# Will this change to a Trainium2 kernel pass its check?

The kernel runs 3 model parts in a row (falcon3, mt5d, qwen306) on the 8 cores of one Trainium2 chip. It is written with Tile and Bass and kept as a source tree under src/, which a build step joins into one file. The check builds it, runs it in the instruction-level simulator with the race detector on, and compares the outputs with a reference. The source before the change passes.

## The change

~~~diff
--- a/src/falcon3/output.py
+++ b/src/falcon3/output.py
@@ -10,14 +10,14 @@
     exchange.open(env, f"y0g_{b.name}", f"f_y0all_{b.name}")
     yield 0, 7.0
     exchange.spread(env, f"y0s_{b.name}", sb[f"f_y_{b.name}"][:].rearrange("p r f -> p (r f)"))
-    env.weaver.signal(f"y0s_{b.name}", 6.0)
+    env.weaver.signal(f"y0s_{b.name}", 12.0)
     yield f"y0s_{b.name}"
     yield "bank:2"
     own = sb[f"f_y0_{b.name}"]
     y = sum8(env, sb[f"f_yall_{b.name}"], 128, 2 * b.n, 2, "y0")
     nc.vector.tensor_copy(own[:], y[:])
     exchange.gather(env, f"y0g_{b.name}", own[:])
-    env.weaver.signal(f"y0g_{b.name}", 8.0)
+    env.weaver.signal(f"y0g_{b.name}", 12.0)
     yield cost(8, 2 * b.n), 1.5
 def store(env, b):
     nc, sb = env.nc, env.sb
--- a/src/qwen306/plan.py
+++ b/src/qwen306/plan.py
@@ -46,9 +46,9 @@
 def loads(env):
     add, ins = env.stream.add, env.ins
     for i in range(4):
-        add(f"q_kn{i}", cache(ins["qwen306_k_past"])[:, i * 4 : i * 4 + 4], "burst0")
+        add(f"q_kn{i}", cache(ins["qwen306_k_past"])[:, i * 4 : i * 4 + 4], f"burst{i // 2}")
     for buf, name in (("q_wq", "w_q"), ("q_wk", "w_k"), ("q_wv", "w_v")):
-        add(buf, tiles(ins, name), "burst0")
+        add(buf, tiles(ins, name), "burst1")
     for i in range(4):
         add(f"q_v{i}", cache(ins["qwen306_v_past"])[:, i * 4 : i * 4 + 4], "burst1")
     add("q_wo", tiles(ins, "w_o"), "burst1")
--- a/src/schedule.py
+++ b/src/schedule.py
@@ -62,11 +62,11 @@
         ("rest", m_tasks.add_part(env, 1, 5)),
         ("down_a1", ffn.down_part(env, a, 1, lambda env: env.weaver.signal("shares_a"))),
         ("down_b1", ffn.down_part(env, b, 1, lambda env: env.weaver.signal("shares_b"))),
-        ("reduce_a", output.reduce(env, a, "sent:m0_s")),
+        ("reduce_a", output.reduce(env, a, "m1_s")),
         ("qwen306", q_tasks.chain(env, 6)),
         ("memory", memory.task(env, 2)),
         ("keys", keys(env)),
-        ("reduce_b", output.reduce(env, b, "sent:m0_w")),
+        ("reduce_b", output.reduce(env, b, "sent:m1_w")),
         ("store_a", output.store(env, a)),
         ("store_b", output.store(env, b)),
     ], URGENT, (18.0, 46.0))
~~~

## Review

The diff moves two q_kn loads and the q_wq, q_wk, q_wv loads from burst0 to burst1, and changes signals and the reduce arguments. Where do the burst names, q_kn, q_wq and the stream's add appear in src/?

~~~text
$ grep -rnE 'burst|q_kn|q_wq|q_wk|q_wv|stream\.|Stream' src
src/schedule.py:39:    yield "loaded:q_kn0"
src/qwen306/plan.py:7:        Buf("q_wq", [128, c.K, 256], BF16),
src/qwen306/plan.py:8:        Buf("q_wk", [128, c.K, 128], BF16),
src/qwen306/plan.py:9:        Buf("q_wv", [128, c.K, 128], BF16),
src/qwen306/plan.py:13:        w += [Buf(f"q_kn{i}", [128, 4, c.ST, 128], BF16), Buf(f"q_v{i}", [128, 4, c.ST, 128], BF16)]
src/qwen306/plan.py:47:    add, ins = env.stream.add, env.ins
src/qwen306/plan.py:49:        add(f"q_kn{i}", cache(ins["qwen306_k_past"])[:, i * 4 : i * 4 + 4], "burst0")
src/qwen306/plan.py:50:    for buf, name in (("q_wq", "w_q"), ("q_wk", "w_k"), ("q_wv", "w_v")):
src/qwen306/plan.py:51:        add(buf, tiles(ins, name), "burst0")
src/qwen306/plan.py:53:        add(f"q_v{i}", cache(ins["qwen306_v_past"])[:, i * 4 : i * 4 + 4], "burst1")
src/qwen306/plan.py:54:    add("q_wo", tiles(ins, "w_o"), "burst1")
src/qwen306/plan.py:56:        add(f"q_wg{i}", tiles(ins, "w_gate")[:, i * 4 : i * 4 + 4, :], "burst2")
src/qwen306/plan.py:57:        add(f"q_wu{i}", tiles(ins, "w_up")[:, i * 4 : i * 4 + 4, :], "burst2")
src/qwen306/plan.py:59:        add(f"q_wd{i}", tiles(ins, "w_down")[:, :, i * 512 : i * 512 + 512], "burst2")
src/qwen306/attention.py:17:    yield "loaded:q_wv"
src/qwen306/attention.py:19:    for i, (w, at) in enumerate((("q_wq", 0), ("q_wq", 128), ("q_wk", 0))):
src/qwen306/attention.py:21:    mm_group(nc, ps[0:16, 128:256], [(sb["q_h"][:, k, :], sb["q_wv"][:, k, :]) for k in range(c.K)])
src/qwen306/cache.py:27:        yield f"loaded:q_kn{b // 4}"
src/qwen306/cache.py:30:        kn, kT = sb[f"q_kn{b // 4}"], sb[f"q_kT{b // 8}"]
src/qwen306/tasks.py:15:    env.stream.wait_for("m_yall_s")
src/qwen306/tasks.py:16:    env.stream.open("burst2")
src/common/stream.py:5:class Stream:
src/common/env.py:6:from src.common.stream import Stream
src/common/env.py:12:        self.stream = Stream(self)
src/common/env.py:40:    plan = place(bufs, recorder.spans, clock, recorder.lent, env.stream.loaded)
src/mt5d/plan.py:53:    add, ins = env.stream.add, env.ins
src/mt5d/plan.py:66:        add(buf, tiles(name), "burst0")
src/mt5d/plan.py:68:    add, ins = env.stream.add, env.ins
src/mt5d/attention.py:97:            env.stream.wait_for(arrived)
src/mt5d/attention.py:98:        for gate in (("cross", "burst0"), ("burst1",))[b.split]:
src/mt5d/attention.py:99:            env.stream.open(gate)
src/falcon3/plan.py:61:    ins, add = env.ins, env.stream.add
src/falcon3/plan.py:88:        env.stream.issue(f"f_x{i}", part, env.nc.scalar if i % 2 else env.nc.sync)
src/falcon3/tasks.py:9:    env.stream.open("x")
src/falcon3/tasks.py:16:    env.stream.open("window")
src/falcon3/tasks.py:17:    env.stream.trickle("between", 2)
src/falcon3/tasks.py:18:    env.stream.trickle("between2", 2)
src/falcon3/tasks.py:66:        env.stream.wait_for("f_xall0")
src/falcon3/tasks.py:68:            env.stream.open(gate)
~~~

The grep placed q_kn waits at src/qwen306/cache.py:27 and src/schedule.py:39, and the opening of burst0 and burst1 at src/mt5d/attention.py:97-99. How does Stream in src/common/stream.py queue, issue, open and wait for a gate?

~~~text
$ cat -n src/common/stream.py | sed -n '1,75p'
1	RING = 14
2	RATE = 0.28e6
3	LATENCY = 2.5
4	PAUSE = 2.0
5	class Stream:
6	    def __init__(self, env):
7	        self.env, self.waiting, self.count, self.free_at, self.loaded = env, [], 0, 0.0, set()
8	        self.ring = [env.tc.alloc_semaphore(f"stream{i}") for i in range(RING)]
9	        self.slow = [env.tc.alloc_semaphore(f"trickle{i}") for i in range(2)]
10	    def add(self, name, source, gate="start"):
11	        self.waiting.append((name, source, gate))
12	    def open(self, gate):
13	        for name, source, g in self.waiting:
14	            if g == gate:
15	                self.issue(name, source)
16	        self.waiting = [w for w in self.waiting if w[2] != gate]
17	    def trickle(self, gate, abreast=1):
18	        self.ring, ring = self.slow[:abreast], self.ring
19	        self.open(gate)
20	        self.ring = ring
21	    def wait_for(self, name):
22	        sync = self.env.nc.sync
23	        sync.keepalive_nop([sync.lower_ap(self.env.sb[name][:])])
24	    def wait_sent(self, name):
25	        sync = self.env.nc.sync
26	        sync.clobber_nop([sync.lower_ap(self.env.sb[name][:])])
27	    def issue(self, name, source, queue=None):
28	        env = self.env
29	        self.loaded.add(name)
30	        sem = self.ring[self.count % len(self.ring)]
31	        self.count += 1
32	        tile = env.sb[name]
33	        with env.tc.tile_critical(done={(sem, 16): [tile]}):
34	            (queue or env.nc.sync).dma_start(out=tile[:], in_=source).then_inc(sem, 16)
35	        pause = 0 if len(self.ring) > 2 else PAUSE / len(self.ring)
36	        self.free_at = max(self.free_at, env.weaver.now) + env.sizes[name] * 128 / RATE + pause
37	        env.weaver.events[f"loaded:{name}"] = self.free_at + LATENCY
~~~

Stream.issue takes ring semaphore count modulo the length of the ring in use (14 outside trickle), and open walks the waiting list in insertion order, so moving loads to another gate can change when they are issued and the times of their loaded events. At src/mt5d/attention.py:97-99, when do burst0 and burst1 open, and what wait stands between?

~~~text
$ cat -n src/mt5d/attention.py | sed -n '50,125p'
50	        starts, of = (0, 0, n), (0, 1, 1)
51	    for h, (tile, at) in enumerate(c.HEADS):
52	        _, row, rows = b.rows[h]
53	        q, lo, hi = env.sb[f"m_q_{b.name}"][at : at + 64, tile, 0:rows], starts[h], starts[h] + n
54	        cuts = [lo] + [x for x in (512, 1024) if lo < x < hi] + [hi]
55	        for x, y in zip(cuts, cuts[1:]):
56	            out = views[of[h]][row : row + rows, x:y]
57	            env.nc.tensor.matmul(out, lhsT=q, rhs=keys[at : at + 64, tile, x - lo : y - lo], start=True, stop=True)
58	    return [views[of[s]][:, starts[s] : starts[s] + n] for s in range(b.slots)]
59	def mixed(env, b, i, p, v, banks):
60	    nc, sb = env.nc, env.sb
61	    n, ptb = len(v), sb[f"m_pt_{b.name}"]
62	    for slot in range(b.slots):
63	        pt = env.ps.tile([128, n, 128], BF16, banks[slot % 2], "pt")
64	        engine, copy = ((nc.vector, nc.vector.tensor_copy), (nc.scalar, nc.scalar.copy))[slot % 2]
65	        def fill():
66	            for k in range(n):
67	                last = transpose(env, pt[:, k, 0 : b.width], p[:, slot, k * 128 : (k + 1) * 128], rows=b.width)
68	            return last
69	        def empty():
70	            return copy(ptb[:, slot * n : slot * n + n, :], pt[:, :, 0 : b.width])
71	        env.pipeline.run(engine, pt, [p, sb["ident"]], [ptb], fill, empty)
72	        yield 0.05 + 0.06 * n, 0
73	    yield 0, 0.3 + 0.07 * n
74	    mix = env.ps.tile([128, 3, 128], F32, banks[2], "mix")
75	    for h, (tile, _) in enumerate(c.HEADS):
76	        if b.slots == 1 and h == 1:
77	            continue
78	        slot, row, rows = b.rows[h]
79	        cols = slice(0, 128) if b.slots == 1 and h == 0 else slice(row, row + rows)
80	        at = c.TILES[tile]
81	        pairs = [(v[k][:, at : at + 128], ptb[:, slot * n + k, cols]) for k in range(n)]
82	        mm_group(nc, mix[:, h, 0 : cols.stop - cols.start], pairs)
83	    out = sb[f"m_mix{i}_{b.name}"]
84	    second = mix[64:128, 0, 64 : 64 + b.w] if b.slots == 1 else mix[64:128, 1, 0 : b.w]
85	    nc.vector.tensor_copy(out[0:64, 0, :], mix[0:64, 0, 0 : b.w])
86	    nc.scalar.copy(out[64:128, 0, :], second)
87	    nc.vector.tensor_copy(out[64:128, 1, :], mix[64:128, 2, 0 : b.w])
88	    exchange.gather(env, f"m{i}_{b.name}", out[:].rearrange("p m t -> p (m t)"))
89	    env.weaver.signal(f"m{i}_{b.name}", 6.0 if b.split else 4.0)
90	    env.weaver.signal(f"sent:m{i}_{b.name}")
91	    yield cost(3 * n, b.w), 0
92	def projected(env, b, i, w, x, out, banks):
93	    nc, sb = env.nc, env.sb
94	    yield f"m{i}_{b.name}"
95	    if i == 0:
96	        for arrived in (("m_restgot", "m_mixall0_s"), ("m_mixall1_s", "m_mixall0_w"))[b.split]:
97	            env.stream.wait_for(arrived)
98	        for gate in (("cross", "burst0"), ("burst1",))[b.split]:
99	            env.stream.open(gate)
100	    mix = sb[f"m_mixall{i}_{b.name}"][:].rearrange("p (g h) (m t) -> p g m h t", h=2, m=2)
101	    halves = 2 if b.split else 1
102	    for j, (lo, hi) in enumerate(b.groups):
103	        y = env.ps.tile([128, hi - lo, b.n], F32, banks[j], "o")
104	        for d in range(lo, hi):
105	            cols = slice(d * 128, (d + 1) * 128)
106	            target = y[:, d - lo, :].rearrange("p (h t) -> p h t", h=halves)
107	            mm_group(nc, target, [(sb[f"{w}{m}"][:, g, cols], mix[:, g, m, 0:halves]) for m in range(2) for g in range(c.G)])
108	            yield cost(8, b.n), 0
109	        nc.vector.tensor_tensor(out[:, lo:hi, :], y[:], x[:, lo:hi, :], ALU.add)
110	        squares(env, b, out[:, lo:hi, :], tiles=slice(lo, hi))
111	        nc.vector.tensor_copy(sb[f"m_h_{b.name}"][:, lo:hi, :], out[:, lo:hi, :])
112	    yield 0, 0.5 + 0.003 * b.n
113	def self_attention(env, b, banks):
114	    sb, s_ = env.sb, b.name
115	    exchange.open(env, f"m0_{s_}", f"m_mixall0_{s_}")
116	    yield "folded:m_wv"
117	    yield project_self(env, b, banks), 0.4
118	    parts = scores(env, b, sb[f"m_k_{s_}"], b.n, banks[:2])
119	    yield cost(3, b.n), 0.1
120	    neg, stat, p, mask = (sb[f"{name}_{s_}"] for name in ("m_neg", "m_stat", "m_ps", "m_mask"))
121	    window = env.ds((1 - env.half_dve) * b.w, b.n) if b.split else slice(0, b.n)
122	    work = [(p[:, i, 0 : b.n], part, stat[:, i, :], neg[:, i, :]) for i, part in enumerate(parts)]
123	    yield from masked_softmax(env, work, mask[:, window], b.n, sb[f"m_r_{s_}"][0 : b.width, :])
124	    yield from mixed(env, b, 0, p, [sb[f"m_v_{s_}"][:, i, :] for i in range(len(b.tiles))], banks)
125	    yield "loaded:m_wo1"
~~~

Burst0 opens in the block that is not split, behind keepalives on m_restgot and m_mixall0_s, and burst1 in the split block, behind keepalives on m_mixall1_s and m_mixall0_w. Hazards now open: loads not yet issued when read, ring semaphore reuse, SBUF overlap, Sync blocking, and reduce bank 2 order. From the diff's third hunk, what does src/schedule.py weave around reduce_a and reduce_b?

~~~text
$ cat -n src/schedule.py | sed -n '1,80p'
1	from src.common import consts, env as environment, exchange, gains
2	from src.falcon3 import config as f
3	from src.falcon3 import ffn, output
4	from src.falcon3 import plan as f_plan
5	from src.falcon3 import tasks as f_tasks
6	from src.mt5d import config as m
7	from src.mt5d import memory, prepare
8	from src.mt5d import plan as m_plan
9	from src.mt5d import tasks as m_tasks
10	from src.qwen306 import cache
11	from src.qwen306 import plan as q_plan
12	from src.qwen306 import tasks as q_tasks
13	URGENT = ("front", "project0", "hidden_a", "short", "whole", "qwen306")
14	DECLARED = ("f_mixall0", "f_mixall1", "f_xall0", "f_xall1")
15	def all_bufs():
16	    return consts.bufs() + gains.bufs() + f_plan.bufs() + m_plan.bufs() + q_plan.bufs()
17	def early(env):
18	    for b in m.BLOCKS.values():
19	        prepare.mask(env, b)
20	    cache.prepare(env)
21	def first_block(env):
22	    yield "hidden_a"
23	    exchange.open(env, "first", "m_firstall")
24	    open_part(env, 0)
25	    def send(env):
26	        m_tasks.send_first(env)
27	        m_tasks.send_part(env, 0)
28	    yield from ffn.down_part(env, f.BLOCKS[0], 0, send)
29	def second_block(env):
30	    yield "hidden_a"
31	    open_part(env, 1)
32	    yield from ffn.down_part(env, f.BLOCKS[1], 0, lambda env: m_tasks.send_part(env, 1))
33	def open_part(env, i):
34	    name, _ = m.PARTS[i]
35	    exchange.open(env, name, f"m_{name}all")
36	    exchange.open(env, f"got:{name}", f"m_{name}got")
37	def keys(env):
38	    yield "sent:m0_s"
39	    yield "loaded:q_kn0"
40	    cache.rope_matrix(env)
41	    yield from cache.keys(env, 2)
42	def play(env):
43	    m_plan.window_loads(env)
44	    f_plan.loads(env)
45	    m_plan.loads(env)
46	    q_plan.loads(env)
47	    a, b = f.BLOCKS
48	    env.weaver.run([
49	        ("front", f_tasks.front(env, early)),
50	        ("project0", f_tasks.project(env, 0)),
51	        ("hidden_a", ffn.hidden_part(env, a, 0)),
52	        ("project1", f_tasks.project(env, 1)),
53	        ("hidden_b", ffn.hidden_part(env, b, 0, grain=8)),
54	        ("hidden_a2", ffn.hidden_part(env, a, 1, grain=8)),
55	        ("hidden_b2", ffn.hidden_part(env, b, 1, grain=8)),
56	        ("fold", m_tasks.fold_gains(env)),
57	        ("down_a", first_block(env)),
58	        ("down_b", second_block(env)),
59	        ("whole", m_tasks.block(env, m.BLOCKS["w"], (0, 3, 1))),
60	        ("short", m_tasks.short(env, (6, 7, 6))),
61	        ("most", m_tasks.add_part(env, 0, 5)),
62	        ("rest", m_tasks.add_part(env, 1, 5)),
63	        ("down_a1", ffn.down_part(env, a, 1, lambda env: env.weaver.signal("shares_a"))),
64	        ("down_b1", ffn.down_part(env, b, 1, lambda env: env.weaver.signal("shares_b"))),
65	        ("reduce_a", output.reduce(env, a, "sent:m0_s")),
66	        ("qwen306", q_tasks.chain(env, 6)),
67	        ("memory", memory.task(env, 2)),
68	        ("keys", keys(env)),
69	        ("reduce_b", output.reduce(env, b, "sent:m0_w")),
70	        ("store_a", output.store(env, a)),
71	        ("store_b", output.store(env, b)),
72	    ], URGENT, (18.0, 46.0))
73	def run(tc, ins, outs):
74	    with tc.manual_schedule():
75	        environment.perform(tc, ins, outs, all_bufs(), DECLARED, play)
~~~

Lines 65 and 69 show reduce_a and reduce_b before the change, gated on sent:m0_s and sent:m0_w, which the diff replaces by m1_s and sent:m1_w; beside them stands the keys task, which starts after sent:m0_s and loaded:q_kn0. In src/qwen306/cache.py, whose line 27 waits for each q_kn, which banks and tiles does the keys task hold while waiting?

~~~text
$ cat -n src/qwen306/cache.py | sed -n '1,60p'
1	from concourse import mybir
2	from src.common import consts, gains
3	from src.common.arena import BF16
4	from src.common.pe import transpose
5	from src.qwen306 import config as c
6	ALU = mybir.AluOpType
7	def prepare(env):
8	    nc, sb = env.nc, env.sb
9	    rot = sb["q_rot"][:]
10	    consts.diagonal(nc, rot, 128, -1.0, ahead=-64)
11	    nc.gpsimd.affine_select(out=rot, in_=rot, pattern=[[-1, 128]], compare_op=ALU.not_equal, fill=1.0, base=64, channel_multiplier=1)
12	    nc.gpsimd.memset(sb["q_maskT"][:], 0.0)
13	    nc.gpsimd.affine_select(
14	        out=sb["q_maskT"][:], in_=sb["q_maskT"][:], pattern=[[-4, 4], [-1, 16], [0, 2]],
15	        compare_op=ALU.is_equal, fill=consts.OFF, base=0, channel_multiplier=1,
16	    )
17	    nc.gpsimd.memset(sb["q_qb"][:], 0.0)
18	    nc.gpsimd.memset(sb["q_qf"][:], 0.0)
19	def rope_matrix(env):
20	    nc, sb = env.nc, env.sb
21	    cos, sin = gains.of(env, "qwen306_cos"), gains.of(env, "qwen306_sin")
22	    nc.vector.tensor_scalar(sb["q_rot"][:], sb["q_rot"][:], sin, None, ALU.mult)
23	    nc.vector.scalar_tensor_tensor(sb["q_rope"][:], sb["ident32"][:], cos, sb["q_rot"][:], ALU.mult, ALU.add)
24	def keys(env, bank):
25	    nc, sb = env.nc, env.sb
26	    for b in range(0, c.B, 2):
27	        yield f"loaded:q_kn{b // 4}"
28	        yield f"bank:{bank}"
29	        ps = env.ps.tile([128, 2, c.ST, 128], BF16, bank, "kT")
30	        kn, kT = sb[f"q_kn{b // 4}"], sb[f"q_kT{b // 8}"]
31	        engine, copy = ((nc.vector, nc.vector.tensor_copy), (nc.scalar, nc.scalar.copy))[b // 2 % 2]
32	        def fill():
33	            for i in range(2):
34	                for s in range(c.ST):
35	                    last = transpose(env, ps[:, i, s, :], kn[:, b % 4 + i, s, :])
36	            return last
37	        def empty():
38	            return copy(kT[:, b % 8 : b % 8 + 2, :], ps[:].rearrange("p b s e -> p b (s e)"))
39	        env.pipeline.run(engine, ps, [kn, sb["ident"]], [kT], fill, empty)
40	        yield 8 * 0.07, 1.3
41	    env.weaver.signal("keys")
~~~

The first grep also placed the reader of q_wq, q_wk and q_wv at src/qwen306/attention.py:17-21. On which waits and in which order does that projection read the three weights that the diff moves to burst1?

~~~text
$ cat -n src/qwen306/attention.py | sed -n '1,60p'
1	from concourse import mybir
2	from src.common import gains
3	from src.common.arena import BF16, F32
4	from src.common.norm import begin_norm, inv_rms, norm
5	from src.common.pe import cost, mm_group, transpose
6	from src.common.softmax import softmax
7	from src.qwen306 import config as c
8	ALU = mybir.AluOpType
9	ACT = mybir.ActivationFunctionType
10	def normed(env, x, gain, bank):
11	    tmp = {name: env.sb["q_" + name][:] for name in ("sq", "xg", "r")}
12	    begin_norm(env, x, gains.of(env, gain), c.K, c.B, tmp)
13	    yield 0, 0.4
14	    yield from norm(env, env.sb["q_h"][:], c.K, c.B, c.D, tmp, bank)
15	def project(env, bank):
16	    nc, sb = env.nc, env.sb
17	    yield "loaded:q_wv"
18	    ps = env.ps.tile([128, 512], F32, bank, "qkv")
19	    for i, (w, at) in enumerate((("q_wq", 0), ("q_wq", 128), ("q_wk", 0))):
20	        mm_group(nc, ps[:, i * 16 : i * 16 + 16], [(sb[w][:, k, at : at + 128], sb["q_h"][:, k, :]) for k in range(c.K)])
21	    mm_group(nc, ps[0:16, 128:256], [(sb["q_h"][:, k, :], sb["q_wv"][:, k, :]) for k in range(c.K)])
22	    nc.scalar.activation(sb["q_sq3"][:], ps[:, 0:48], ACT.Square)
23	    nc.vector.tensor_copy(sb["q_vn"][:], ps[0:16, 128:256])
24	    yield cost(24, 16) + cost(8, 128), 0.4
25	    sums = env.ps.tile([128, 48], F32, bank + 1, "sums")
26	    nc.tensor.matmul(sums[:], lhsT=sb["ones32"][:], rhs=sb["q_sq3"][:], start=True, stop=True)
27	    r = sb["q_r3"]
28	    inv_rms(env, r[:], sums[:], c.HEAD)
29	    for name, cols in (("qwen306_g_qn", slice(0, 32)), ("qwen306_g_kn", slice(32, 48))):
30	        nc.vector.scalar_tensor_tensor(sb["q_qk"][:, cols], ps[:, cols], gains.of(env, name), r[:, cols], ALU.mult, ALU.mult)
31	    yield 0.3, 1.2
32	    turned = env.ps.tile([128, 48], F32, bank, "turned")
33	    nc.tensor.matmul(turned[:], lhsT=sb["q_rope"][:], rhs=sb["q_qk"][:], start=True, stop=True)
34	    blocks = sb["q_qb"][:].rearrange("p (c b) n -> p c b n", b=4)
35	    q = turned[:, 0:32].rearrange("p (g c b) -> p c b g", g=2, c=4)
36	    for b in range(4):
37	        nc.vector.tensor_scalar(blocks[:, :, b, 2 * b : 2 * b + 2], q[:, :, b, :], c.SCALE, None, ALU.mult)
38	    nc.scalar.copy(sb["q_kx"][:], turned[:, 32:48])
39	    full = sb["q_qf"][:, :, 0:8].rearrange("p c (b g) -> p c b g", g=2)
40	    nc.scalar.activation(full, q, ACT.Copy, scale=c.SCALE)
41	    yield 0.2, 1.2
42	def attend(env, bank):
43	    nc, sb = env.nc, env.sb
44	    s = env.ps.tile([128, 1024], F32, bank, "s")
45	    for b in range(c.B):
46	        rows = slice(b // 4 * 32, b // 4 * 32 + 32)
47	        nc.tensor.matmul(s[rows, 0 : c.PAST], lhsT=sb["q_qb"][:, b, :], rhs=sb[f"q_kT{b // 8}"][:, b % 8, :], start=b % 4 == 0, stop=b % 4 == 3)
48	    new = s[:, c.PAST : c.COLS]
49	    nc.tensor.matmul(new, lhsT=sb["q_qf"][:].rearrange("p c n -> p (c n)"), rhs=sb["q_kx"][:], start=True, stop=False)
50	    nc.tensor.matmul(new, lhsT=sb["q_maskT"][:], rhs=sb["ident"][0 : c.B, 0 : c.B], start=False, stop=True)
51	    yield 2.4, 0.2
52	    yield from softmax(env, [(sb["q_p"][:], s[:, 0 : c.COLS], sb["q_stat"][:])], c.COLS)
53	    yield "loaded:q_v3"
54	    pt = env.ps.tile([128, 5, 128], BF16, bank, "pt")
55	    for k in range(5):
56	        n = 128 if k < 4 else c.B
57	        transpose(env, pt[0:n, k, :], sb["q_p"][:, k * 128 : k * 128 + n])
58	    nc.vector.tensor_copy(sb["q_pt"][:, 0:2, :], pt[:, 0:2, :])
59	    nc.scalar.copy(sb["q_pt"][:, 2:4, :], pt[:, 2:4, :])
60	    nc.vector.tensor_copy(sb["q_pt"][0 : c.B, 4, :], pt[0 : c.B, 4, :])
~~~

Keys waits for a q_kn tile before each group of transposes and shares bank 2, and project reads q_wq and q_wk behind loaded:q_wv, then q_rope from cache.py:23 at line 33. From the first hunk, what do reduce and store in src/falcon3/output.py wait for and exchange?

~~~text
$ cat -n src/falcon3/output.py | sed -n '1,45p'
1	from src.common import exchange
2	from src.common.arena import BF16
3	from src.common.exchange import sum8
4	from src.common.pe import cost, transpose
5	def reduce(env, b, after):
6	    nc, sb = env.nc, env.sb
7	    yield f"shares_{b.name}"
8	    yield after
9	    exchange.open(env, f"y0s_{b.name}", f"f_yall_{b.name}")
10	    exchange.open(env, f"y0g_{b.name}", f"f_y0all_{b.name}")
11	    yield 0, 7.0
12	    exchange.spread(env, f"y0s_{b.name}", sb[f"f_y_{b.name}"][:].rearrange("p r f -> p (r f)"))
13	    env.weaver.signal(f"y0s_{b.name}", 6.0)
14	    yield f"y0s_{b.name}"
15	    yield "bank:2"
16	    own = sb[f"f_y0_{b.name}"]
17	    y = sum8(env, sb[f"f_yall_{b.name}"], 128, 2 * b.n, 2, "y0")
18	    nc.vector.tensor_copy(own[:], y[:])
19	    exchange.gather(env, f"y0g_{b.name}", own[:])
20	    env.weaver.signal(f"y0g_{b.name}", 8.0)
21	    yield cost(8, 2 * b.n), 1.5
22	def store(env, b):
23	    nc, sb = env.nc, env.sb
24	    yield f"y0g_{b.name}"
25	    got, out = sb[f"f_y0all_{b.name}"], sb[f"f_out_{b.name}"]
26	    tiles = got[:].rearrange("p r (m t) -> p (r m) t", m=2)
27	    for i in range(2):
28	        yield "bank:2"
29	        ps = env.ps.tile([b.n, 8, 128], BF16, 2, "nat")
30	        engine, copy = ((nc.vector, nc.vector.tensor_copy), (nc.scalar, nc.scalar.copy))[i]
31	        def fill():
32	            for k in range(8):
33	                last = transpose(env, ps[:, k, :], tiles[:, i * 8 + k, :])
34	            return last
35	        def empty():
36	            return copy(out[:, i * 1024 : (i + 1) * 1024], ps[:].rearrange("p k n -> p (k n)"))
37	        env.pipeline.run(engine, ps, [got, sb["ident"]], [out], fill, empty)
38	        yield 8 * 0.07, 2.8
39	    env.lend(out[:])
40	    nc.scalar.dma_start(out=env.outs[0][b.t0 : b.t0 + b.n, :], in_=out[:])
~~~

The printed lines leave the event signals, the bank waits and the chain of Qwen tasks unread. Which lines of src/ signal, yield or define them, and which line makes the chain wait for keys?

~~~text
$ grep -rnE 'signal\(|yield f?"|bank:|def (gather|spread|open|run|pick|place|wait|chain)|exchange\.(open|gather|spread)|wait_for|wait_sent' src
src/schedule.py:22:    yield "hidden_a"
src/schedule.py:23:    exchange.open(env, "first", "m_firstall")
src/schedule.py:30:    yield "hidden_a"
src/schedule.py:33:def open_part(env, i):
src/schedule.py:35:    exchange.open(env, name, f"m_{name}all")
src/schedule.py:36:    exchange.open(env, f"got:{name}", f"m_{name}got")
src/schedule.py:38:    yield "sent:m0_s"
src/schedule.py:39:    yield "loaded:q_kn0"
src/schedule.py:63:        ("down_a1", ffn.down_part(env, a, 1, lambda env: env.weaver.signal("shares_a"))),
src/schedule.py:64:        ("down_b1", ffn.down_part(env, b, 1, lambda env: env.weaver.signal("shares_b"))),
src/schedule.py:73:def run(tc, ins, outs):
src/qwen306/attention.py:17:    yield "loaded:q_wv"
src/qwen306/attention.py:53:    yield "loaded:q_v3"
src/qwen306/cache.py:27:        yield f"loaded:q_kn{b // 4}"
src/qwen306/cache.py:28:        yield f"bank:{bank}"
src/qwen306/cache.py:41:    env.weaver.signal("keys")
src/qwen306/blocks.py:16:    exchange.gather(env, f"q{i}", sb[f"q_send{i}"][:].rearrange("p k b -> p (k b)"))
src/qwen306/blocks.py:17:    env.weaver.signal(f"q{i}", 4.0)
src/qwen306/blocks.py:19:    yield f"q{i}"
src/qwen306/blocks.py:26:    yield "loaded:q_wu1"
src/qwen306/blocks.py:33:    yield "loaded:q_wd1"
src/qwen306/tasks.py:13:def chain(env, bank):
src/qwen306/tasks.py:14:    yield "m2_s"
src/qwen306/tasks.py:15:    env.stream.wait_for("m_yall_s")
src/qwen306/tasks.py:18:    exchange.open(env, "q0", "q_recv0")
src/qwen306/tasks.py:21:    yield "keys"
src/qwen306/tasks.py:23:    exchange.open(env, "q1", "q_recv1")
src/qwen306/tasks.py:24:    yield "loaded:q_wo"
src/common/arena.py:29:def place(bufs, spans, clock, lent, loaded):
src/common/stream.py:12:    def open(self, gate):
src/common/stream.py:21:    def wait_for(self, name):
src/common/stream.py:24:    def wait_sent(self, name):
src/common/weave.py:11:    def signal(self, name, delay=0.0):
src/common/weave.py:19:        if need is not None and need.startswith("bank:"):
src/common/weave.py:38:            if self.warm[0] <= self.now <= min(at - 0.5, self.warm[1]) and self.banks.get("bank:2", 0.0) <= self.now:
src/common/weave.py:50:    def run(self, tasks, urgent, warm_times):
src/common/weave.py:78:            if held is not None and held.startswith("bank:"):
src/common/exchange.py:9:    def open(self, name, dst):
src/common/exchange.py:25:def open(env, name, dst):
src/common/exchange.py:27:def gather(env, name, src):
(120 lines in all)
~~~

Reduce opens y0s and y0g after its gate, line 15 takes bank 2, and store follows y0g; the chain at src/qwen306/tasks.py:14-24 waits for m2_s, keys and loaded:q_wo, with its projection line not shown. How does src/common/exchange.py order opens, sends, counts and semaphores?

~~~text
$ cat -n src/common/exchange.py | sed -n '1,75p'
1	from src.common.arena import F32
2	GROUPS = [list(range(8))]
3	class Exchanges:
4	    def __init__(self, env, cc, declared):
5	        self.env, self.cc, self.declared, self.taken, self.live = env, cc, declared, 0, {}
6	    def sem(self):
7	        self.taken += 1
8	        return self.cc.sems[self.taken - 1]
9	    def open(self, name, dst):
10	        out, word = self.env.sb[dst][:], None
11	        if dst not in self.declared:
12	            word = self.sem()
13	            self.cc.shared_outs = (*self.cc.shared_outs, out)
14	            signal = self.cc.remote_sem_update_broadcast(word, release=[out])
15	            word = (word, signal.ins.remote_sem_inc())
16	        self.live[name] = (dst, word, self.sem())
17	    def send(self, name, src, how, pattern):
18	        dst, word, data = self.live.pop(name)
19	        self.env.lend(src)
20	        cc, out = self.cc, self.env.sb[dst][:]
21	        if word is not None:
22	            cc.wait_inc(*word, block_collective=True)
23	        inc = cc.remote_dma_broadcast_einops(out, src, remote_sem=data, **{how: pattern})
24	        cc.wait_inc(data, inc, acquire=[out])
25	def open(env, name, dst):
26	    env.exchanges.open(name, dst)
27	def gather(env, name, src):
28	    env.exchanges.send(name, src, "repeat", "R p f -> S p R f")
29	def spread(env, name, src):
30	    env.exchanges.send(name, src, "rearrange", "R p (S f) -> S p R f")
31	def sum8(env, recv, rows, cols, bank, name="sum"):
32	    ps = env.ps.tile([rows, cols], F32, bank, name)
33	    for r in range(8):
34	        env.nc.tensor.matmul(ps[:], lhsT=env.sb["ident"][0:rows, 0:rows], rhs=recv[:, r, :], start=r == 0, stop=r == 7)
35	    return ps
~~~

Grep placed signal, the bank waits and run in src/common/weave.py at lines 11, 19, 38, 50 and 78. How does the weaver choose between events, bank waits and urgent tasks, and can a never-signalled or later event stall it?

~~~text
$ cat -n src/common/weave.py | sed -n '1,80p'
1	from src.common.pe import warm
2	PATIENCE = 1.3
3	OP = 0.3
4	SMALL_OP = 0.22
5	SMALL = ("short", "qwen306")
6	class Weaver:
7	    def __init__(self, env, order=None):
8	        self.env, self.now, self.step, self.events, self.banks = env, 0.0, 0, {}, {}
9	        self.replay, self.order, self.log, self.born = order, [], [], 0
10	        self.free = {"vector": 0.0, "scalar": 0.0}
11	    def signal(self, name, delay=0.0):
12	        assert name not in self.events, name
13	        self.events[name] = None
14	        self._raised.append((name, delay))
15	    def spawn(self, generator):
16	        self._spawned.append(generator)
17	    def ready_at(self, task):
18	        at, need = task["at"], task["need"]
19	        if need is not None and need.startswith("bank:"):
20	            at = max(at, self.banks.get(need, 0.0))
21	        elif need is not None:
22	            when = self.events.get(need)
23	            at = float("inf") if when is None else max(at, when)
24	        return at
25	    def may_run(self, task, soon):
26	        return task["name"] in self.urgent or self.now + task["pe"] <= soon + PATIENCE
27	    def new(self, name, generator):
28	        self.born += 1
29	        return dict(id=self.born, name=name, gen=generator, at=self.now, need=None, pe=0.0)
30	    def choose(self, live):
31	        while True:
32	            soon = min((self.ready_at(t) for t in live if t["name"] in self.urgent), default=float("inf"))
33	            ready = [t for t in live if self.ready_at(t) <= self.now and self.may_run(t, soon)]
34	            if ready:
35	                return ready[0]
36	            at = min(self.ready_at(t) for t in live if self.ready_at(t) > self.now)
37	            assert at < float("inf"), f"tasks wait for ever: {[(t['name'], t['need']) for t in live]}"
38	            if self.warm[0] <= self.now <= min(at - 0.5, self.warm[1]) and self.banks.get("bank:2", 0.0) <= self.now:
39	                return None
40	            self.now = at
41	    def delay(self, task):
42	        if task["pe"] > 3.0:
43	            return 0.0
44	        late, op = 0.0, SMALL_OP if task["name"] in SMALL else OP
45	        for engine, count in self.env.counts(self.step).items():
46	            start = max(self.now, self.free[engine])
47	            self.free[engine] = start + count * op
48	            late = max(late, start - self.now)
49	        return late
50	    def run(self, tasks, urgent, warm_times):
51	        self.urgent, self.warm = urgent, warm_times
52	        live = [self.new(name, gen) for name, gen in tasks]
53	        while live:
54	            if self.replay:
55	                task = next((t for t in live if t["id"] == self.replay[len(self.order)]), None)
56	            else:
57	                task = self.choose(live)
58	            self.order.append(task and task["id"])
59	            if task is None:
60	                warm(self.env, 1, 2)
61	                self.now += 0.25
62	                continue
63	            self.advance(live, task)
64	    def advance(self, live, task):
65	        held, task["need"], self._raised, self._spawned = task["need"], None, [], []
66	        self.step += 1
67	        self.env.begin(self.step)
68	        begun = self.now
69	        said = next(task["gen"], None)
70	        done = said is None
71	        said = said or (0.0, 0.0)
72	        if isinstance(said, str):
73	            task["need"] = said
74	        else:
75	            self.now += said[0]
76	            task["pe"] = said[0]
77	            task["at"] = self.now + said[1] + self.delay(task)
78	            if held is not None and held.startswith("bank:"):
79	                self.banks[held] = task["at"]
80	        place = live.index(task)
~~~

Each open takes its own semaphore for the data, and one more for the word if the destination is not declared; a send with a word first makes a blocking wait for it. When it chooses a task, the weaver asserts if none is ready and none has a finite later time. From the first grep, env.py:40 passes spans, clock, lent and loaded to place. In src/common/arena.py, how does place keep later loads and longer-lived f_y tiles apart, and when does it run out?

~~~text
$ cat -n src/common/arena.py | sed -n '1,80p'
1	from concourse import mybir
2	SBUF_BYTES = 207 * 1024
3	BANK = 2048
4	F32, BF16 = mybir.dt.float32, mybir.dt.bfloat16
5	WIDTH = {F32: 4, BF16: 2}
6	class Buf:
7	    def __init__(self, name, shape, dtype):
8	        self.name, self.shape, self.dtype = name, list(shape), dtype
9	        size = WIDTH[dtype]
10	        for n in shape[1:]:
11	            size *= n
12	        self.bytes = -(-size // 32) * 32
13	        self.offset = self.first = self.last = self.since = self.until = self.margin = None
14	def solve(bufs, slack=0.0):
15	    placed = []
16	    def apart(a, b):
17	        first, then = (a, b) if a.last < b.first else (b, a)
18	        margin = first.margin if first.margin > 5 else first.margin * slack
19	        return first.last < then.first and first.until + margin <= then.since
20	    for b in sorted(bufs, key=lambda b: (-b.bytes, b.first)):
21	        at = 0
22	        for o in sorted((o for o in placed if not apart(o, b)), key=lambda o: o.offset):
23	            if at + b.bytes <= o.offset:
24	                break
25	            at = max(at, o.offset + o.bytes)
26	        b.offset = at
27	        placed.append(b)
28	    return max(b.offset + b.bytes for b in placed)
29	def place(bufs, spans, clock, lent, loaded):
30	    used = [b for b in bufs if b.name in spans]
31	    for b in used:
32	        b.first, b.last = spans[b.name]
33	        b.since, b.until = clock[b.first], clock[b.last]
34	        b.margin = 12.0 if b.name in lent else 3.0
35	        if b.name in loaded:
36	            b.margin = 0.0
37	    for slack in (1.5, 1.0, 0.6, 0.3, 0.0):
38	        if solve(used, slack) <= SBUF_BYTES:
39	            return {b.name: b for b in used}
40	    raise AssertionError(f"SBUF plan needs {solve(used)} of {SBUF_BYTES} bytes")
41	class Arena:
42	    def __init__(self, pool, plan):
43	        self.pool, self.plan, self.tiles = pool, plan, {}
44	    def __getitem__(self, name):
45	        if name not in self.tiles:
46	            b = self.plan[name]
47	            self.tiles[name] = self.pool.tile(b.shape, b.dtype, name=name, offset=b.offset)
48	        return self.tiles[name]
49	class Banks:
50	    def __init__(self, pool):
51	        self.pool, self.count = pool, 0
52	    def tile(self, shape, dtype, bank, name="ps"):
53	        self.count += 1
54	        return self.pool.tile(list(shape), dtype, name=f"{name}_{self.count}", offset=bank * BANK)
~~~

Place solves over recorded spans and falls back to slack 0.0, so overlap is excluded by span, but the real byte total was not shown. Stream.issue line 30 reuses each ring semaphore after 14 loads: do the docs say whether tile_critical's done semaphore waits for its earlier load before reuse?

~~~text
$ grep -rnE 'tile_critical|done=|done semaphore|[Rr]eus.*semaphore|semaphore.*reus' docs
(library or docs, not printed)
~~~

The docs grep pointed to docs/trainium-docs/programming-models/02-tile.md:147-149: done values count from section entry, so sections may share a semaphore, and Tile shares the ordering. The printed lines do not spell out a wait before reuse, and the SBUF total is unread, so both stay open at low weight. Does the changed kernel pass the check?

## Verdict

1. The change moves q_kn2, q_kn3, q_wq, q_wk and q_wv from burst0 to burst1, gates reduce_a and reduce_b on m1_s and sent:m1_w, and lengthens two signal delays.
2. Unwritten reads: stream.py:33-37 issues the load inside a critical section that names its tile and only then sets its loaded event. cache.py:27 waits per q_kn tile; attention.py:17 waits for q_wv, which plan.py:50-51 adds after q_wq and q_wk. These waits still hold with burst1.
3. Ring semaphores: plan.py keeps the insertion order of the moved loads. Line 30 reuses a semaphore after 14 loads. The Tile page says sections with done may share one and values count from entry. A wait before reuse is likely; its code was not read.
4. Exchanges: exchange.py:12-16 takes separate semaphores per open, and line 22 waits for the word before the send. A later reduce moves its opens and sends later, and with separate semaphores per open no count is shared.
5. Deadlock: mixed signals m1_s and sent:m1_w at lines 89-90 if called with i equal to 1, which is likely. Sync's keepalives at mt5d/attention.py:96-97 need m_mixall1_s sent earlier; that order is likely kept, but not proved.
6. Memory: arena.py:14-40 replans from the recorded spans. Longer f_y lives cost bytes while later loads free bytes. The total was not read; this risk weighs most, and the plan likely fits.

Forecast: passes.

## The check

~~~text
tile_stack_falcon3_mt5d_qwen306.py: 38 modules, 1764 lines
Relative error of output 0 in the simulator: 4.513e-03
Relative error of output 1 in the simulator: 7.306e-03
Relative error of output 2 in the simulator: 7.107e-03
1 passed
~~~

## What the pass rests on

The changed kernel passed, with relative errors 4.513e-03, 7.306e-03 and 7.107e-03. The first grep showed wait_for and open of burst2 at src/qwen306/tasks.py:15-16: in which order does the chain emit its projection, its wait for keys and attend?

~~~text
$ cat -n src/qwen306/tasks.py | sed -n '1,40p'
1	from concourse import mybir
2	from src.common import exchange
3	from src.common.exchange import sum8
4	from src.qwen306 import attention, blocks
5	from src.qwen306 import config as c
6	ALU = mybir.AluOpType
7	def take(env, bank):
8	    nc, sb = env.nc, env.sb
9	    total = sum8(env, sb["m_yall_s"], 128, 96, bank, "y1")[:].rearrange("p (k t) -> p k t", k=6)
10	    nc.vector.tensor_copy(sb["q_x"][:, 0:6, :], total)
11	    nc.scalar.copy(sb["q_x"][:, 6:8, :], total[:, 0:2, :])
12	    yield 0.5, 0.3
13	def chain(env, bank):
14	    yield "m2_s"
15	    env.stream.wait_for("m_yall_s")
16	    env.stream.open("burst2")
17	    yield from take(env, bank)
18	    exchange.open(env, "q0", "q_recv0")
19	    yield from attention.normed(env, env.sb["q_x"][:], "qwen306_g_a", bank)
20	    yield from attention.project(env, bank)
21	    yield "keys"
22	    yield from attention.attend(env, bank)
23	    exchange.open(env, "q1", "q_recv1")
24	    yield "loaded:q_wo"
25	    sb = env.sb
26	    def out_proj(k, d):
27	        return sb["q_wo"][:, k, d * 128 : d * 128 + 128]
28	    yield from blocks.shared_sum(env, 0, sb["q_x1"][:], out_proj, sb["q_mix"], c.G, sb["q_x"][:], bank)
29	    yield from blocks.ffn(env, bank)
30	    yield from blocks.output(env, bank)
~~~

The schedule names m_tasks.block and m_tasks.short for the tasks whole and short, and the burst openings in projected hang on their progress. In src/mt5d/tasks.py, in which order does whole emit its self and cross attention?

~~~text
$ cat -n src/mt5d/tasks.py | sed -n '1,80p'
1	from src.common import exchange, gains
2	from src.common.exchange import sum8
3	from src.common.norm import fold
4	from src.mt5d import attention, ffn, prepare
5	from src.mt5d import config as c
6	def send_first(env):
7	    y = env.sb["f_y_a"][:].rearrange("p r (m t) -> p (r m) t", m=2)
8	    out = env.sb["m_first"]
9	    env.nc.vector.tensor_copy(out[:].rearrange("p (k t) -> p k t", k=c.K), y[:, 0 : c.K, 0:16])
10	    exchange.gather(env, "first", out[:])
11	    env.weaver.signal("first", 8.0)
12	def send_part(env, i):
13	    name, n = c.PARTS[i]
14	    y = env.sb[("f_y_a", "f_y_b")[i]][:].rearrange("p r (m t) -> p (r m) t", m=2)[:, 0 : c.K, 0:n]
15	    out = env.sb[f"m_{name}"]
16	    for k in range(c.K):
17	        by_core = out[:].rearrange("p r (k t) -> p k r t", k=c.K)[:, k]
18	        (env.nc.gpsimd if k % 3 == 2 else env.nc.vector).tensor_copy(by_core, y[:, k, :].rearrange("p (r t) -> p r t", r=8))
19	    exchange.spread(env, name, out[:].rearrange("p r f -> p (r f)"))
20	    env.weaver.signal(name, 9.0)
21	def add_part(env, i, bank):
22	    name, n = c.PARTS[i]
23	    sb, own = env.sb, n // 8
24	    yield name
25	    total = sum8(env, sb[f"m_{name}all"], 128, c.K * own, bank, "x0")
26	    env.nc.vector.tensor_copy(sb[f"m_{name}own"][:].rearrange("p k t -> p (k t)"), total[:])
27	    exchange.gather(env, f"got:{name}", sb[f"m_{name}own"][:].rearrange("p k t -> p (k t)"))
28	    env.weaver.signal(f"got:{name}", 7.0)
29	    yield 0.5, 0.3
30	def fold_gains(env):
31	    for gain, weights in (("mt5d_g_a", ("m_wq", "m_wk", "m_wv")), ("mt5d_g_c", ("m_wcq",)), ("mt5d_g_m", ("m_wg", "m_wu"))):
32	        for w in weights:
33	            yield f"loaded:{w}"
34	            yield from fold(env, env.sb[w], gains.of(env, gain), c.K)
35	            env.weaver.signal(f"folded:{w}", 0.5)
36	def block(env, b, banks):
37	    yield "hidden_a"
38	    prepare.zeros(env, b)
39	    x0 = env.sb[b.x0]
40	    for i, (name, n) in enumerate(c.PARTS):
41	        yield f"got:{name}"
42	        out = x0[:, :, 128 * i : 128 * i + n].rearrange("p k (r t) -> p k r t", r=8)
43	        got = env.sb[f"m_{name}got"][:].rearrange("p r (k t) -> p k r t", k=c.K)
44	        for k in range(c.K):
45	            (env.nc.gpsimd if k % 3 == 2 else env.nc.vector).tensor_copy(out[:, k], got[:, k])
46	        cols = slice(128 * i, 128 * i + n)
47	        attention.squares(env, b, x0[:, :, cols], cols=cols)
48	        yield 0, 0.9
49	    yield from attention.self_attention(env, b, banks)
50	    yield from attention.cross_attention(env, b, banks)
51	    exchange.open(env, f"m2_{b.name}", f"m_yall_{b.name}")
52	    yield from ffn.shares(env, b, banks)
53	    yield from ffn.output(env, b, banks)
54	def short(env, banks):
55	    sb, b = env.sb, c.BLOCKS["s"]
56	    yield "hidden_a"
57	    prepare.zeros(env, b)
58	    yield "first"
59	    total = sum8(env, sb["m_firstall"], 128, 96, banks[0], "x0")
60	    env.nc.vector.tensor_copy(sb["m_x0_s"][:].rearrange("p k t -> p (k t)"), total[:])
61	    attention.squares(env, b, total[:].rearrange("p (k t) -> p k t", k=c.K))
62	    yield 0.4, 0.3
63	    yield from attention.self_attention(env, b, banks)
64	    yield from attention.cross_attention(env, b, banks)
65	    exchange.open(env, "m2_s", "m_yall_s")
66	    yield from ffn.shares(env, b, banks)
67	    exchange.gather(env, "m2_s", sb["m_y_s"][:].rearrange("p r k -> p (r k)"))
68	    env.weaver.signal("m2_s", 3.5)
~~~

The first grep placed burst0 loads of another model at src/mt5d/plan.py:66, ahead of q_kn0 in the waiting list. Which shapes do the cross and burst0 loads that come before q_kn0 have?

~~~text
$ cat -n src/mt5d/plan.py | sed -n '1,80p'
1	from src.common.arena import BF16, F32, Buf
2	from src.mt5d import config as c
3	def bufs():
4	    out = [
5	        Buf("m_mem0", [128, 3, c.D], BF16),
6	        Buf("m_mem1", [128, 2, c.D], BF16),
7	        Buf("m_memT", [128, c.K, c.S], BF16),
8	        Buf("m_kc", [128, 2, c.S], BF16),
9	        Buf("m_vc", [128, c.SK, c.HW], BF16),
10	        Buf("m_first", [128, c.K * 16], BF16),
11	        Buf("m_firstall", [128, 8, c.K * 16], BF16),
12	        Buf("m_x0_s", [128, c.K, 16], BF16),
13	        Buf("m_x0_w", [128, c.K, 192], BF16),
14	        Buf("m_wd", [128, 2, c.D], BF16),
15	    ]
16	    out += [Buf(name, [128, c.G, c.D], BF16) for name in ("m_wo0", "m_wo1", "m_wco0", "m_wco1")]
17	    out += [Buf(name, [128, c.K, c.HW], BF16) for name in ("m_wck", "m_wcv", "m_wq", "m_wk", "m_wv", "m_wcq")]
18	    out += [Buf(name, [128, c.K, c.OWN_FFN], BF16) for name in ("m_wg", "m_wu")]
19	    for name, n in c.PARTS:
20	        out += [Buf(f"m_{name}{x}", [128, 8, c.K * n // 8], BF16) for x in ("", "all", "got")]
21	        out.append(Buf(f"m_{name}own", [128, c.K, n // 8], BF16))
22	    for b in c.BLOCKS.values():
23	        n, w, s, rows = b.n, b.w, b.name, b.width
24	        out += [
25	            Buf(f"m_mask_{s}", [rows, n + (w if b.split else 0)], BF16),
26	            Buf(f"m_h_{s}", [128, c.K, n], BF16),
27	            Buf(f"m_sq_{s}", [128, c.K, n], BF16),
28	            Buf(f"m_r_{s}", [128, n], F32),
29	            Buf(f"m_x1_{s}", [128, c.K, n], F32),
30	            Buf(f"m_x2_{s}", [128, c.K, n], F32),
31	            Buf(f"m_q_{s}", [128, 2, 128], BF16),
32	            Buf(f"m_k_{s}", [128, 2, n], BF16),
33	            Buf(f"m_v_{s}", [128, len(b.tiles), c.HW], BF16),
34	            Buf(f"m_neg_{s}", [rows, b.slots, n], F32),
35	            Buf(f"m_stat_{s}", [rows, 6, 3], F32),
36	            Buf(f"m_ps_{s}", [rows, b.slots, b.pad], BF16),
37	            Buf(f"m_pc_{s}", [rows, b.slots, c.S], BF16),
38	            Buf(f"m_pt_{s}", [128, b.slots * c.SK, b.width], BF16),
39	            Buf(f"m_gu_{s}", [128, 2, 2, n], F32),
40	            Buf(f"m_t_{s}", [128, 2, n], F32),
41	            Buf(f"m_z_{s}", [128, 2, n], F32),
42	            Buf(f"m_hid_{s}", [128, 2, n], BF16),
43	            Buf(f"m_y_{s}", [128, 8, c.K * b.part], BF16),
44	            Buf(f"m_yall_{s}", [128, 8, c.K * (b.part if b.split else 16)], BF16),
45	            Buf(f"m_y1_{s}", [128, c.K * b.part], BF16),
46	            Buf(f"m_y1n_{s}", [b.part, c.D], BF16),
47	            Buf(f"m_y1all_{s}", [b.part, 8, c.D], BF16),
48	        ]
49	        for i in range(2):
50	            out += [Buf(f"m_mix{i}_{s}", [128, 2, w], BF16), Buf(f"m_mixall{i}_{s}", [128, 8, 2 * w], BF16)]
51	    return out
52	def loads(env):
53	    add, ins = env.stream.add, env.ins
54	    def tiles(name):
55	        return ins["mt5d_" + name].rearrange("(k p) n -> p k n", p=128)
56	    def rows(name, source, gate):
57	        v = ins["mt5d_" + source].rearrange("(g q) n -> q g n", g=c.G)
58	        for i, at in enumerate(c.TILES):
59	            add(f"{name}{i}", v[at : at + 128], gate)
60	    for buf, name in (("m_wq", "w_q"), ("m_wk", "w_k"), ("m_wv", "w_v")):
61	        add(buf, tiles(name), "mt5d")
62	    rows("m_wo", "w_o", "mt5d")
63	    add("m_wcq", tiles("w_cq"), "cross")
64	    rows("m_wco", "w_co", "cross")
65	    for buf, name in (("m_wg", "w_gate"), ("m_wu", "w_up"), ("m_wd", "w_down")):
66	        add(buf, tiles(name), "burst0")
67	def window_loads(env):
68	    add, ins = env.stream.add, env.ins
69	    add("m_wck", ins["mt5d_w_ck"].rearrange("(k p) n -> p k n", p=128), "window")
70	    mem = ins["mt5d_mem"].rearrange("(k p) n -> p k n", p=128)
71	    add("m_mem0", mem[:, 0:3, :], "window")
72	    add("m_mem1", mem[:, 3:5, :], "window")
73	    add("m_wcv", ins["mt5d_w_cv"].rearrange("(k p) n -> p k n", p=128), "window")
~~~

Line 14 of src/qwen306/tasks.py puts the chain behind m2_s; its projection comes before its wait for keys. Lines 40-50 of src/mt5d/tasks.py take whole from self to cross attention, without a time to compare with keys, and src/mt5d/plan.py gives shapes whose byte sum was not taken. Do the keys reads fail without their loaded events?

The keys task rests on the loaded events of the q_kn loads: src/schedule.py:39 and src/qwen306/cache.py:27 hold it until Stream.issue has emitted each q_kn load. With both yields gone, keys can start on sent:m0_s, while src/mt5d/attention.py:94-99 opens burst0 only after m0_s, signalled with a delay of 4.0 at line 89. The transposes of q_kn0 are then likely emitted before its load, and should read unwritten or foreign bytes.

~~~diff
--- a/src/qwen306/cache.py
+++ b/src/qwen306/cache.py
@@ -24,7 +24,6 @@
 def keys(env, bank):
     nc, sb = env.nc, env.sb
     for b in range(0, c.B, 2):
-        yield f"loaded:q_kn{b // 4}"
         yield f"bank:{bank}"
         ps = env.ps.tile([128, 2, c.ST, 128], BF16, bank, "kT")
         kn, kT = sb[f"q_kn{b // 4}"], sb[f"q_kT{b // 8}"]
--- a/src/schedule.py
+++ b/src/schedule.py
@@ -36,7 +36,6 @@
     exchange.open(env, f"got:{name}", f"m_{name}got")
 def keys(env):
     yield "sent:m0_s"
-    yield "loaded:q_kn0"
     cache.rope_matrix(env)
     yield from cache.keys(env, 2)
 def play(env):
~~~

Bad read: the check likely reports an uninitialized or potentially conflicting read by the PE transposes of q_kn0, which are emitted before the load of that tile; no race name and no deadlock is expected.

~~~text
tile_stack_falcon3_mt5d_qwen306.py: 38 modules, 1762 lines
E   concourse.bass_interp.WorkerFailure: Worker process crashed during simulation: 1 (exit code 1), 2 (exit code 1), 4 (exit code 1), 5 (exit code 1), 6 (exit code 1), 7 (exit code 1), 8 (exit code 1)
E   Worker 1 raised bass_rust.NonfiniteError: kT_67_2126 has 272 nan elements, 0.20751953125%
E   caused by RuntimeError: in instruction I-2140: OpDebugInfo(OpDebugInfoData { op_name: None, tensorizer_id: None, filename: Some("tile_stack_falcon3_mt5d_qwen306.py"), lineno: Some(1466), bass_funcname: Some("qwen306_cache__keys.<locals>.empty"), kernel_name: Some("test_tile_stack_falcon3_mt5d_qwen306:timed_kernel"), 
E   (The other workers' errors are in this exception's `raised`, and on stderr.)
1 failed
~~~

## Why

The change moves q_kn2 and q_kn3 to burst1, but src/qwen306/cache.py:27 still holds each group of transposes until the loaded event of its q_kn tile, which Stream.issue sets at src/common/stream.py:37 after emitting the load at line 34. The changed kernel passed; with that yield and the one at src/schedule.py:39 removed, the check failed in the keys task. The runs isolate neither yield, nor the moved weights, nor the new reduce gates.

The forecast for the try slipped in expecting an uninitialized or conflicting read at the transposes: worker 1 raised NonfiniteError on kT_67_2126, with 272 nan elements, in the copy of empty. The message does not name the q_kn tile behind them.

In these runs the keys task held with its loaded waits in place and failed with both removed.

Read before the verdict: src/common/stream.py:1-75, src/mt5d/attention.py:50-125, src/schedule.py:1-80, src/qwen306/cache.py:1-60, src/qwen306/attention.py:1-60, src/falcon3/output.py:1-45, src/common/exchange.py:1-75, src/common/weave.py:1-80, src/common/arena.py:1-80.
